# Will this change to a Trainium2 kernel pass its check?

The kernel runs 3 model parts in a row (jina, sd15, granite350) on the 8 cores of one Trainium2 chip. It is written with Tile and Bass and kept as a source tree under src/, which a build step joins into one file. The check builds it, runs it in the instruction-level simulator with the race detector on, and compares the outputs with a reference. The source before the change passes.

## The change

~~~diff
--- a/src/common/consts.py
+++ b/src/common/consts.py
@@ -25,11 +25,12 @@
     ])
 def make(k):
     c = k.const
-    with Section(k, "consts", c.eye_f, c.eye, c.ones, *c.eps.values()) as s:
+    with Section(k, "consts", c.eye_f, c.eye, *c.eps.values()) as s:
+        d = s.dve(k.dve.memset(c.ones[:], 1.0))
+        s.out(s.DVE, d, c.ones)
         for t in c.raw:
             d = s.dve(k.dve.memset(t[:], 0.0))
             s.out(s.DVE, d, t)
-        s.dve(k.dve.memset(c.ones[:], 1.0))
         for e, t in c.eps.items():
             s.dve(k.dve.memset(t[:], e))
         s.dve(k.dve.tensor_copy(out=c.eye[:], in_=c.eye_f[:]))
--- a/src/common/stream.py
+++ b/src/common/stream.py
@@ -3,10 +3,12 @@
         self.k = k
         self.rings = {"sp": [k.tc.alloc_semaphore(f"load_sp{i}") for i in range(10)], "act": [k.tc.alloc_semaphore(f"load_act{i}") for i in range(6)]}
         self.turn = {"sp": 0, "act": 0}
-    def load(self, name, loads, queue="sp"):
+    def load(self, name, loads, queue="sp", after=None):
         ring, done, total, own = self.rings[queue], {}, {}, {}
         engine = {"sp": self.k.sp, "act": self.k.act}[queue]
         with self.k.tc.tile_critical(name=name, done=done):
+            if after is not None:
+                engine.keepalive_nop([engine.lower_ap(after[:])])
             for tensor, dst, src in loads:
                 if tensor.name not in own:
                     own[tensor.name] = ring[self.turn[queue] % len(ring)], tensor
@@ -18,6 +20,8 @@
                 engine.dma_start(out=dst, in_=src).then_inc(sem, 16)
                 total[sem] = total.get(sem, 0) + 16
             last = {}
+            if after is not None:
+                last[own[loads[0][0].name][0]] = [after]
             for sem, tensor in own.values():
                 last.setdefault(sem, []).append(tensor)
             for sem, tensors in last.items():
--- /dev/null
+++ b/src/common/warm.py
@@ -0,0 +1,8 @@
+from src.common.section import Section
+def warm(k, bank, n):
+    ones = k.const.ones
+    with Section(k, "warm", ones, bank) as s:
+        for _ in range(n):
+            last = k.pe.matmul(bank[:, 0:512], lhsT=ones[:], rhs=ones[:].unsqueeze(1).to_broadcast([128, 4, 128]), start=True, stop=True)
+        s.pe(last)
+
--- a/src/granite/attend.py
+++ b/src/granite/attend.py
@@ -42,10 +42,14 @@
         p = s.act(k.act.activation(out=t.p_new[:], in_=new, func=ACT.Exp, scale=SCALE))
         k.pe.wait_ge(s.ACT, a)
         n = s.pe(mm.acc(k, sums, ((c.ones[:, 0:64], t.pt[:, parity].rearrange("p b h -> p (b h)")) for parity in range(2))))
-        for i in range(PAIRS):
-            b, h = divmod(i, KV)
-            at = HEADS * b + 4 * h
-            last = mm.acc(k, mix[:, at : at + 4], ((t.values[i // 16][:, i % 16, 64 * x : 64 * x + 64], t.pt[:, x, b, 4 * h : 4 * h + 4]) for x in range(2)))
+        for x in range(2):
+            for i in range(PAIRS):
+                b, h = divmod(i, KV)
+                at = HEADS * b + 4 * h
+                last = k.pe.matmul(
+                    mix[:, at : at + 4], lhsT=t.values[i // 16][:, i % 16, 64 * x : 64 * x + 64], rhs=t.pt[:, x, b, 4 * h : 4 * h + 4],
+                    start=x == 0 and i == 0, stop=x == 1, skip_group_check=True,
+                )
         _normalize(k, s, n, p, s.pe(last), mix, sums)
 def _maxima(k, s, at, turned, rows):
     t = k.granite
--- a/src/granite/load.py
+++ b/src/granite/load.py
@@ -6,14 +6,12 @@
     return [(part, part[:], src[:, STEP * i : STEP * i + STEP, :]) for i, part in enumerate(parts)]
 def _weight(k, w, name):
     return w, w[:], k.ins[f"granite350_w_{name}"][:, :].rearrange(TILED, p=128)
-def past_keys(k):
-    k.stream.load("g_load_keys", _past(k, "k", k.granite.past))
-def projections(k):
+def past_keys(k, after):
+    k.stream.load("g_load_keys", _past(k, "k", k.granite.past), after=after)
+def past_values(k, after):
+    k.stream.load("g_load_values", _past(k, "v", k.granite.values), after=after)
+def weights(k, names, after):
     t = k.granite
-    k.stream.load("g_load_qkv", [_weight(k, w, x) for w, x in ((t.wq, "q"), (t.wk, "k"), (t.wv, "v"), (t.wo, "o"))])
-def past_values(k):
-    k.stream.load("g_load_values", _past(k, "v", k.granite.values))
-def feed(k):
-    t = k.granite
-    k.stream.load("g_load_feed", [_weight(k, w, x) for w, x in ((t.w_gate, "gate"), (t.w_up, "up"), (t.w_down, "down"))])
+    tensors = {"q": t.wq, "k": t.wk, "v": t.wv, "o": t.wo, "gate": t.w_gate, "up": t.w_up, "down": t.w_down}
+    k.stream.load("g_load_w", [_weight(k, tensors[x], x) for x in names], after=after)
 
--- a/src/jina/attend.py
+++ b/src/jina/attend.py
@@ -21,11 +21,11 @@
     slots = p.part.slots
     return [SimpleNamespace(p=p, i=i, slot=slot, c=c, b=(first + 3 * i + c) % 2) for i, slot in enumerate(slots) for c in range(3)]
 def scores(k, u, bank):
-    t, b, eye = k.jina, u.b, k.const.eye
+    t, b = k.jina, u.b
     rows = slice(64, 128) if u.c == 1 else slice(0, 64)
     q, key = (t.q_c, t.k_c) if u.c == 2 else (t.q_ab, t.k_ab)
     both = lambda ap: ap.rearrange("p (a j) -> p a j", a=2)
-    with Section(k, "j_scores", q, key, t.bias[u.c], t.s[b], t.low[b], t.sum[b], t.inv[b], eye) as s:
+    with Section(k, "j_scores", q, key, t.bias[u.c], t.s[b], t.low[b]) as s:
         for lo, hi in ((0, 512), (512, 768)):
             last = k.pe.matmul(bank[:, lo:hi], lhsT=q[rows, 128 * u.slot : 128 * u.slot + 128], rhs=key[rows, lo:hi], start=True, stop=True)
         n = s.pe(last)
@@ -37,16 +37,15 @@
         s.out(s.DVE, d, bank)
         k.act.wait_ge(s.DVE, d)
         a = s.act(k.act.activation(out=t.p[b][:], in_=t.s[b][:], func=ACT.Exp, bias=t.low[b][:], scale=-1.0, accum_out=t.sum[b][:]))
-        s.out(s.ACT, a, t.p[b])
-        k.dve.wait_ge(s.ACT, a)
+        s.out(s.ACT, a, t.p[b], t.sum[b])
+def turn(k, u):
+    t, b, b4, b5 = k.jina, u.b, k.ps.b4, k.ps.b5
+    with Section(k, "j_turn", t.pt[b], t.sum[b], t.inv[b], k.const.eye) as s:
+        at = lambda j: slice(128 * j, 128 * j + 128)
         d = s.dve(k.dve.reciprocal(out=t.inv[b][:], in_=t.sum[b][:]))
         k.dve.wait_ge(s.DVE, d)
-        d = s.dve(k.dve.tensor_scalar(out=t.diag[b][:], in0=eye[:], scalar1=t.inv[b][:], scalar2=None, op0=ALU.mult))
-        s.out(s.DVE, d, t.diag[b])
-def turn(k, u):
-    t, b, b4, b5 = k.jina, u.b, k.ps.b4, k.ps.b5
-    with Section(k, "j_turn", t.pt[b]) as s:
-        at = lambda j: slice(128 * j, 128 * j + 128)
+        d = s.dve(k.dve.tensor_scalar(out=t.diag[b][:], in0=k.const.eye[:], scalar1=t.inv[b][:], scalar2=None, op0=ALU.mult))
+        k.pe.wait_ge(s.DVE, d)
         for j in range(4):
             last = mm.turn(k, b4[:, at(j)], t.p[b][:, at(j)], t.diag[b][:])
         n = s.pe(last)
--- a/src/jina/plan.py
+++ b/src/jina/plan.py
@@ -14,6 +14,7 @@
         _feed(p, r)
     t.xo = r.place("j_xo", [96, D])
     t.xo_t = r.place("j_xo_t", [128, TILES, 96], F32)
+    t.y_s = r.place("s_y", [32, 640])
     return t
 def _attention(t, r):
     t.x = [r.place(f"j_x{i}", [128, D]) for i in range(6)]
--- a/src/jina/qkv.py
+++ b/src/jina/qkv.py
@@ -2,13 +2,14 @@
 from src.common import mm, vectors
 from src.common.section import Section
 ACT, ALU = mybir.ActivationFunctionType, mybir.AluOpType
+def turn(k):
+    t = k.jina
+    with Section(k, "j_turn_x", *t.x, t.x_t, k.const.eye, k.ps.P0, k.ps.P1) as s:
+        _turn(k, s)
 def project(k):
-    t, ps, eye = k.jina, k.ps, k.const.eye
-    used = (*t.x, t.x_t, t.wq, t.wk, t.wv, t.k_ab, t.k_c, t.q_ab, t.q_c, t.v, eye, k.const.vec[0], ps.P0, ps.P1, ps.b4, ps.b5, ps.b6, ps.b7)
+    t, ps = k.jina, k.ps
+    used = (t.x_t, t.wq, t.wk, t.wv, t.k_ab, t.k_c, t.q_ab, t.q_c, t.v, k.const.vec[0], ps.P0, ps.P1, ps.b4, ps.b5, ps.b6, ps.b7)
     with Section(k, "j_qkv", *used) as s:
-        free = _turn(k, s)
-        for sem, at in free[-2:]:
-            k.pe.wait_ge(sem, at)
         _project(k, s)
 def _turn(k, s):
     t, free = k.jina, []
@@ -26,7 +27,6 @@
         else:
             k.dve.wait_ge(s.PE, n)
             free.append((s.DVE, s.dve(k.dve.tensor_copy(out=dst, in_=src))))
-    return free
 def _features(k, ps, w, lo, hi, n):
     t = k.jina
     for a in range(0, n, 512):
--- a/src/schedule.py
+++ b/src/schedule.py
@@ -1,5 +1,6 @@
 from src.common import consts, exchange, ffn, norm, rows_out, vectors
 from src.common.ctx import Ctx
+from src.common.warm import warm
 from src.granite import attend as g_attend
 from src.granite import config as granite
 from src.granite import feed as g_feed
@@ -44,16 +45,18 @@
     consts.load_own(k)
     vectors.load(k, name(jina.VECTORS)[:3], "act")
     ffn.table(k, ffn.LOGS)
+    warm(k, k.ps.b7, 10)
     vectors.load(k, name(jina.VECTORS)[3:], "sp")
     k.dve.memset(k.jina.wo_c[64:128], 0.0)
     j_load.own(k)
     s_load.memory(k)
     vectors.load(k, name(sd15.VECTORS + granite.VECTORS), "sp")
-    s_load.weights(k)
+    s_load.attention(k)
     g_keys.shift_table(k)
     j_attend.bias_tiles(k)
     for p in (k.jina.crit, k.jina.rest):
         k.dve.memset(p.mix[:], 0.0)
+    j_qkv.turn(k)
     vectors.make(k, 0, k.ps.b7)
     j_qkv.project(k)
 def _jina(k):
@@ -62,41 +65,40 @@
     a, b, c = j_attend.scores, j_attend.turn, j_attend.mix
     u = j_attend.units(crit, 0) + j_attend.units(rest, 3)
     a(k, u[0], ps.P0), a(k, u[1], ps.P1), b(k, u[0]), a(k, u[2], ps.P0), c(k, u[0])
-    b(k, u[1]), a(k, u[3], ps.P1), c(k, u[1]), b(k, u[2]), c(k, u[2])
+    b(k, u[1]), c(k, u[1]), b(k, u[2]), c(k, u[2])
     exchange.scatter(k, crit.mix_in[:], crit.mix[:])
     j_mixer.own_rows(k)
-    b(k, u[3]), a(k, u[4], ps.P0), c(k, u[3])
+    a(k, u[3], ps.P0), b(k, u[3]), a(k, u[4], ps.P0), c(k, u[3])
+    s_load.feed(k, crit.mix_in)
     j_mixer.project(k, crit)
-    b(k, u[4]), a(k, u[5], ps.P0)
     norm.layer(k, j_mixer.job(k, crit, "a"))
     exchange.gather(k, crit.all[:], crit.x1_b[:].rearrange(FLAT))
     ffn.table(k, ffn.TANH)
     j_mixer.add_bias(k, crit)
-    c(k, u[4]), b(k, u[5]), a(k, u[6], ps.P0), c(k, u[5]), b(k, u[6]), a(k, u[7], ps.P0), c(k, u[6])
+    b(k, u[4]), a(k, u[5], ps.P0), c(k, u[4]), b(k, u[5]), a(k, u[6], ps.P0), c(k, u[5])
     banks = (ps.P1[:, 0:512], 0), (ps.P1[:, 512:1024], 1), (ps.b6[:], 2)
     ffn.whole(k, j_mixer.net(k, crit), (ps.P1, ps.b6), banks)
     ffn.table(k, ffn.LOGS)
     exchange.scatter(k, crit.sums[:], crit.all[:])
-    b(k, u[7]), a(k, u[8], ps.P0), c(k, u[7]), b(k, u[8]), c(k, u[8])
-    g_load.past_keys(k)
-    g_load.projections(k)
+    b(k, u[6]), a(k, u[7], ps.P0), c(k, u[6]), b(k, u[7]), a(k, u[8], ps.P0), c(k, u[7])
+    vectors.make(k, 1, ps.b4)
     j_mixer.total(k, crit)
     norm.layer(k, j_mixer.job(k, crit, "m"))
 def _sd15(k):
     t, ps, rest = k.sd15, k.ps, k.jina.rest
     every, sums = t.all[:, :, 0:160], t.sums[:, :, 0:160]
+    b, c, u = j_attend.turn, j_attend.mix, j_attend.units(rest, 3)
     net = j_mixer.net(k, rest)
-    vectors.make(k, 1, ps.b4)
-    g_keys.rotation(k)
     norm.layer(k, s_own.first_job(k, k.jina.crit.y_t))
     exchange.gather(k, every, t.h[:].rearrange(FLAT))
+    b(k, u[5]), c(k, u[5])
     exchange.scatter(k, rest.mix_in[:], rest.mix[:])
     s_own.residual(k, k.jina.crit.y_t)
     s_memory.make(k)
-    rows_out.turn(k, k.jina.crit.y_t, k.jina.crit.y, 6, 32, ps.P0)
+    g_keys.rotation(k)
     s_own.scores(k)
+    g_load.past_keys(k, t.qk)
     j_mixer.project(k, rest)
-    g_load.feed(k)
     s_own.values(k)
     exchange.scatter(k, sums, every)
     norm.layer(k, j_mixer.job(k, rest, "a"))
@@ -104,47 +106,59 @@
     exchange.gather(k, t.cross[:], t.pack[:])
     s_cross.total(k)
     norm.layer(k, s_cross.job(k, "c"))
+    ffn.table(k, ffn.TANH)
     s_cross.add_bias(k, "sd15_b_co")
-    g_keys.turn(k, 0)
-    s_cross.attend(k)
+    s_cross.scores(k)
+    g_load.weights(k, "qkv", t.cross_q)
+    ffn.part_gate(k, net, 0)
+    s_cross.values(k)
+    ffn.table(k, ffn.LOGS)
     s_cross.project(k)
+    ffn.part_up(k, net, 0)
     norm.layer(k, s_cross.job(k, "m"))
     exchange.gather(k, every, t.h[:].rearrange(FLAT))
     ffn.table(k, ffn.TANH)
     s_cross.add_bias(k, "sd15_b_down")
     j_mixer.add_bias(k, rest)
-    g_load.past_values(k)
-    ffn.part_gate(k, net, 0), ffn.part_up(k, net, 0)
+    g_keys.turn(k, 0), g_keys.turn(k, 1), g_keys.turn(k, 2), g_keys.turn(k, 3)
+    g_load.weights(k, "o", t.all)
     ffn.whole(k, s_feed.net(k), (ps.P1, ps.b6, ps.b7), ((ps.b7[:], 0), (ps.P1[:, 0:512], 0), (ps.P1[:, 512:1024], 1)))
     exchange.scatter(k, sums, every)
-    ffn.part_gate(k, net, 1), ffn.part_up(k, net, 1), ffn.part_gate(k, net, 2), ffn.part_up(k, net, 2)
+    ffn.part_gate(k, net, 1), ffn.part_up(k, net, 1)
     ffn.table(k, ffn.LOGS)
+    g_load.past_values(k, t.sums)
     s_feed.total(k)
 def _granite(k):
     t, ps, rest, crit = k.granite, k.ps, k.jina.rest, k.jina.crit
     every, sums = t.all[:, :, 0:128], t.sums[:, :, 0:128]
     net = j_mixer.net(k, rest)
-    for i in range(1, 8):
-        g_keys.turn(k, i)
     g_project.start(k, k.sd15.y_t)
     norm.rms(k, g_project.job(k, "a"))
+    g_keys.turn(k, 4), g_keys.turn(k, 5)
+    g_project.project(k)
+    ffn.table(k, ffn.TANH)
+    ffn.part_gate(k, net, 2), ffn.part_up(k, net, 2)
+    g_keys.turn(k, 6), g_keys.turn(k, 7)
+    g_load.weights(k, ("gate", "up", "down"), t.prod)
     for m in range(6):
         ffn.part_down(k, net, m)
     exchange.scatter(k, rest.sums[:], rest.all[:])
+    g_attend.attend(k)
+    ffn.table(k, ffn.LOGS)
+    rows_out.turn(k, crit.y_t, crit.y, 6, 32, ps.P0)
     rows_out.send(k, "j_crit", crit.y, 32, 768, k.outs[0][0:256, :])
     rows_out.turn(k, k.sd15.y_t, k.sd15.y, 5, 32, ps.P0)
-    g_project.project(k)
-    rows_out.send(k, "s", k.sd15.y, 32, 640, k.outs[1][:, :])
-    g_attend.attend(k)
-    j_mixer.total(k, rest)
-    norm.layer(k, j_mixer.job(k, rest, "m"))
     g_feed.out_project(k)
     norm.rms(k, g_project.job(k, "m"))
     exchange.gather(k, every, t.h[:].rearrange(FLAT))
     ffn.table(k, ffn.TANH)
-    rows_out.turn(k, rest.y_t, rest.y, 6, 64, ps.P0)
+    j_mixer.total(k, rest)
     ffn.whole(k, g_feed.net(k), (ps.P1, ps.b6, ps.b7), ((ps.b6[:], 0), (ps.b7[:], 0)))
     exchange.scatter(k, sums, every)
+    ffn.table(k, ffn.LOGS)
+    norm.layer(k, j_mixer.job(k, rest, "m"))
+    rows_out.turn(k, rest.y_t, rest.y, 6, 64, ps.P0)
+    rows_out.send(k, "s", k.sd15.y, 32, 640, k.outs[1][:, :])
     rows_out.send(k, "j_rest", rest.y, 64, 768, k.outs[0][256:768, :])
     g_feed.total(k)
     rows_out.turn(k, t.y_t, t.y, 8, 16, ps.P0)
--- a/src/sd15/cross.py
+++ b/src/sd15/cross.py
@@ -27,25 +27,29 @@
     t, bank = k.sd15, k.ps.P1
     with Section(k, "s_total_own", t.sums, t.x, k.const.eye, bank) as s:
         _added(k, s, bank[:, 0:FLAT], s.pe(ffn.total(k, t.sums[:, :, 0:FLAT], bank[:, 0:FLAT])))
-def attend(k):
+def _head(ap, h):
+    return ap[:, ROWS * h : ROWS * h + ROWS]
+def scores(k):
     t, ps = k.sd15, k.ps
     one, two = ps.P1[:, 0:512], ps.P1[:, 512:1024]
-    used = (t.h, t.wcq, t.cross, t.cross_q, t.cross_mix, t.p, t.pt, *t.diag, t.low, t.neg, t.sum, t.inv, k.const.eye, ps.P1, ps.b6)
-    with Section(k, "s_cross", *used) as s:
-        head = lambda ap, h: ap[:, ROWS * h : ROWS * h + ROWS]
+    with Section(k, "s_cross", t.h, t.wcq, t.cross, t.cross_q, t.low, t.neg, t.sum, t.inv, k.const.eye, ps.P1) as s:
         for h in range(HEADS):
-            last = mm.acc(k, head(one[0:WIDTH], h), ((t.wcq[:, f, WIDTH * h : WIDTH * h + WIDTH], t.h[:, f, :]) for f in range(TILES)))
+            last = mm.acc(k, _head(one[0:WIDTH], h), ((t.wcq[:, f, WIDTH * h : WIDTH * h + WIDTH], t.h[:, f, :]) for f in range(TILES)))
         n = s.pe(last)
         k.act.wait_ge(s.PE, n)
         a = s.act(k.act.copy(out=t.cross_q[:], in_=one[0:WIDTH, 0 : HEADS * ROWS]))
         k.pe.wait_ge(s.ACT, a)
         for h in range(HEADS):
             g, j = divmod(h, 4)
-            last = k.pe.matmul(two[32 * j : 32 * j + 32, MEM * g : MEM * g + MEM], lhsT=head(t.cross_q, h), rhs=t.cross[0:WIDTH, h, 0:MEM], start=True, stop=True, tile_position=(0, 32 * j))
+            last = k.pe.matmul(two[32 * j : 32 * j + 32, MEM * g : MEM * g + MEM], lhsT=_head(t.cross_q, h), rhs=t.cross[0:WIDTH, h, 0:MEM], start=True, stop=True, tile_position=(0, 32 * j))
         n = s.pe(last)
         a, d = softmax.rows(k, s, two[:, 0 : 2 * MEM].rearrange("p (g n) -> p g n", g=2), t.p[:, :, 0:MEM], t, 2, SCALE, n)
-        k.pe.wait_ge(s.ACT, a)
-        k.pe.wait_ge(s.DVE, d)
+        s.out(s.ACT, a, t.p)
+        s.out(s.DVE, d, *t.diag)
+def values(k):
+    t, ps = k.sd15, k.ps
+    mix = ps.P1[0:WIDTH, 0 : HEADS * ROWS]
+    with Section(k, "s_cross_values", t.cross, t.cross_mix, t.p, t.pt, *t.diag, ps.P1, ps.b6) as s:
         for g in range(2):
             last = mm.turn(k, ps.b6[:, 128 * g : 128 * g + 128], t.p[:, g, 0:MEM], t.diag[g][:])
         n = s.pe(last)
@@ -53,10 +57,10 @@
         a = s.act(k.act.copy(out=t.pt[:, 0], in_=ps.b6[:, 0:256]))
         k.pe.wait_ge(s.ACT, a)
         for h in range(HEADS):
-            last = k.pe.matmul(head(one[0:WIDTH], h), lhsT=t.cross[:, h, MEM : MEM + WIDTH], rhs=t.pt[:, 0, 32 * h : 32 * h + 32], start=True, stop=True)
+            last = k.pe.matmul(_head(mix, h), lhsT=t.cross[:, h, MEM : MEM + WIDTH], rhs=t.pt[:, 0, 32 * h : 32 * h + 32], start=True, stop=True)
         n = s.pe(last)
         k.act.wait_ge(s.PE, n)
-        s.act(k.act.copy(out=t.cross_mix[:], in_=one[0:WIDTH, 0 : HEADS * ROWS]))
+        s.act(k.act.copy(out=t.cross_mix[:], in_=mix))
 def project(k):
     t, bank = k.sd15, k.ps.P1
     with Section(k, "s_project", t.wco, t.cross_mix, t.x, bank) as s:
--- a/src/sd15/load.py
+++ b/src/sd15/load.py
@@ -4,14 +4,18 @@
     loads = [(t.mem, t.mem[:], ins["sd15_mem"][:, :])]
     loads += [(w, w[:], ins[f"sd15_w_{x}"][:, :].rearrange(TILED, p=128)) for w, x in ((t.wck, "ck"), (t.wcv, "cv"))]
     k.stream.load("s_load_memory", loads)
-def weights(k):
+def _weight(k, w, x):
+    return w, w[:], k.ins[f"sd15_w_{x}"][:, :].rearrange(TILED, p=128)
+def attention(k):
     t, ins = k.sd15, k.ins
-    weight = lambda w, x: (w, w[:], ins[f"sd15_w_{x}"][:, :].rearrange(TILED, p=128))
-    down = ins["sd15_w_down"]
     k.stream.load("s_load", [
-        weight(t.wq, "q"), weight(t.wk, "k"), weight(t.wv, "v"), (t.wo, t.wo[:], ins["sd15_w_o"][:, :]),
-        weight(t.wcq, "cq"), (t.wco, t.wco[:], ins["sd15_w_co"][:, :].rearrange("(h e) c -> e h c", h=8)),
-        weight(t.w_gate, "gate"), weight(t.w_up, "up"),
+        _weight(k, t.wq, "q"), _weight(k, t.wk, "k"), _weight(k, t.wv, "v"), (t.wo, t.wo[:], ins["sd15_w_o"][:, :]),
+        _weight(k, t.wcq, "cq"), (t.wco, t.wco[:], ins["sd15_w_co"][:, :].rearrange("(h e) c -> e h c", h=8)),
+    ])
+def feed(k, after):
+    t, down = k.sd15, k.ins["sd15_w_down"]
+    k.stream.load("s_load_feed", [
+        _weight(k, t.w_gate, "gate"), _weight(k, t.w_up, "up"),
         (t.w_down, t.w_down[:, 0:2, :], down[0:256, :].rearrange(TILED, p=128)), (t.w_down, t.w_down[0:64, 2, :], down[256:320, :]),
-    ])
+    ], after=after)
 
--- a/src/sd15/plan.py
+++ b/src/sd15/plan.py
@@ -2,7 +2,7 @@
 from src.common.arena import F32
 from src.sd15.config import D, HEADS, KEYS, MEM, ROWS, TILES, WIDTH
 def place(arena, jina):
-    t = SimpleNamespace(all=jina.crit.all, sums=jina.crit.sums, big=jina.crit.big, hid=jina.crit.hid, y=jina.crit.y)
+    t = SimpleNamespace(all=jina.crit.all, sums=jina.crit.sums, big=jina.crit.big, hid=jina.crit.hid, y=jina.y_s)
     w = arena.region("sd15_weights")
     t.wcq, t.wco = w.place("s_wcq", [128, TILES, D]), w.place("s_wco", [WIDTH, HEADS, D])
     t.wq, t.wk, t.wv = (w.place(f"s_w{x}", [128, TILES, WIDTH]) for x in "qkv")
~~~

## Review

The diff adds an "after" tile to stream.load, with a keepalive_nop on the queue's engine and an entry of that tile in done under the first load's semaphore. Does the full text of src/common/stream.py show how the waits, the ring semaphores and the done table order the loads?

~~~text
$ cat -n src/common/stream.py | sed -n '1,60p'
1	class Stream:
2	    def __init__(self, k):
3	        self.k = k
4	        self.rings = {"sp": [k.tc.alloc_semaphore(f"load_sp{i}") for i in range(10)], "act": [k.tc.alloc_semaphore(f"load_act{i}") for i in range(6)]}
5	        self.turn = {"sp": 0, "act": 0}
6	    def load(self, name, loads, queue="sp"):
7	        ring, done, total, own = self.rings[queue], {}, {}, {}
8	        engine = {"sp": self.k.sp, "act": self.k.act}[queue]
9	        with self.k.tc.tile_critical(name=name, done=done):
10	            for tensor, dst, src in loads:
11	                if tensor.name not in own:
12	                    own[tensor.name] = ring[self.turn[queue] % len(ring)], tensor
13	                    self.turn[queue] += 1
14	                    sem = own[tensor.name][0]
15	                    if sem in total:
16	                        engine.wait_ge(sem, total[sem])
17	                sem = own[tensor.name][0]
18	                engine.dma_start(out=dst, in_=src).then_inc(sem, 16)
19	                total[sem] = total.get(sem, 0) + 16
20	            last = {}
21	            for sem, tensor in own.values():
22	                last.setdefault(sem, []).append(tensor)
23	            for sem, tensors in last.items():
24	                done[(sem, total[sem])] = [t[:] for t in tensors]
~~~

In src/common/stream.py lines 7 to 24 the first load of each tensor takes the next ring semaphore, a repeat of a semaphore is waited on only inside one critical section, and done goes to tile_critical. The diff also places s_y in src/jina/plan.py in a region r; which region is that, and which tiles precede it there?

~~~text
$ cat -n src/jina/plan.py | sed -n '1,75p'
1	from types import SimpleNamespace
2	from src.common.arena import F32
3	from src.jina.config import CRIT, D, HIDDEN, REST, TILES
4	def place(arena):
5	    t = SimpleNamespace(crit=SimpleNamespace(part=CRIT), rest=SimpleNamespace(part=REST))
6	    _attention(t, arena.region("jina_attn"))
7	    w = arena.region("jina_weights")
8	    t.wo_ab, t.wo_c = (w.place(f"j_wo_{x}", [128, 4, D]) for x in ("ab", "c"))
9	    t.w_gate, t.w_up = (w.place(f"j_w_{x}", [128, TILES, HIDDEN]) for x in ("gate", "up"))
10	    t.w_down = w.place("j_w_down", [128, HIDDEN // 128, D])
11	    r = arena.region("jina_rows")
12	    for p in (t.crit, t.rest):
13	        _rows(p, r)
14	        _feed(p, r)
15	    t.xo = r.place("j_xo", [96, D])
16	    t.xo_t = r.place("j_xo_t", [128, TILES, 96], F32)
17	    return t
18	def _attention(t, r):
19	    t.x = [r.place(f"j_x{i}", [128, D]) for i in range(6)]
20	    t.x_t = r.place("j_x_t", [128, TILES, D])
21	    t.wq, t.wk, t.wv = (r.place(f"j_w{x}", [128, TILES, 192]) for x in "qkv")
22	    t.gap = r.place("j_gap", [128, 2, 640], F32)
23	    t.slope = r.place("j_slope", [128, 3], F32)
24	    t.slope_b = r.place("j_slope_b", [128, 3])
25	    t.bias = [r.place(f"j_bias{c}", [128, 2, 640], F32) for c in range(3)]
26	    t.k_ab, t.k_c = r.place("j_k_ab", [128, D]), r.place("j_k_c", [64, D])
27	    t.q_ab, t.q_c = r.place("j_q_ab", [128, 384]), r.place("j_q_c", [64, 384])
28	    t.v = r.place("j_v", [128, 6, 192])
29	    t.s = [r.place(f"j_s{i}", [128, D], F32) for i in range(2)]
30	    t.p = [r.place(f"j_p{i}", [128, D]) for i in range(2)]
31	    t.pt = [r.place(f"j_pt{i}", [128, D]) for i in range(2)]
32	    t.diag = [r.place(f"j_diag{i}", [128, 128]) for i in range(2)]
33	    t.low, t.sum, t.inv = ([r.place(f"j_{x}{i}", [128, 1], F32) for i in range(2)] for x in ("low", "sum", "inv"))
34	def _rows(p, r):
35	    n, rows = p.part.name, p.part.rows
36	    p.mix = r.place(f"j_mix_{n}", [128, 8, rows])
37	    p.mix_in = r.place(f"j_mix_in_{n}", [128, 8, rows])
38	    p.x1 = r.place(f"j_x1_{n}", [128, TILES, rows], F32)
39	    p.x1_b = r.place(f"j_x1_b_{n}", [128, TILES, rows])
40	    p.all = r.place(f"j_all_{n}", [128, 8, TILES * rows])
41	    p.sums = r.place(f"j_sums_{n}", [128, 8, TILES * rows])
42	    p.y_t = r.place(f"j_y_t_{n}", [128, TILES, rows])
43	    p.y = r.place(f"j_y_{n}", [rows, D])
44	    p.z, p.c, p.w = (r.place(f"j_{x}_{n}", [128, TILES, rows], F32) for x in "zcw")
45	    p.z_b, p.q = (r.place(f"j_{x}_{n}", [128, TILES, rows]) for x in ("z_b", "q"))
46	    p.r = r.place(f"j_r_{n}", [128, 2, rows], F32)
47	def _feed(p, r):
48	    n, rows = p.part.name, p.part.count
49	    p.big = [[r.place(f"j_f{i}{j}_{n}", [128, rows], F32) for i in range(3)] for j in range(2 if rows == 256 else 1)]
50	    p.hid = [r.place(f"j_hid{m}_{n}", [128, rows]) for m in range(3)]
~~~

The plan shows that s_y would lie in jina_rows behind j_xo_t at lines 15 to 16 and that jina_attn holds the p, diag, sum and inv tiles at lines 30 to 33. Where are regions and their placement set, and where do semaphores and the def of out stand over src?

~~~text
$ grep -rnE 'def region|def place|region\(|alias|over\(|\.free|def out|tile_critical|alloc_semaphore|keepalive|release|alloc_sbuf|def load' src
src/common/section.py:5:        self._body = k.tc.tile_critical(name=name, done=self.done)
src/common/section.py:14:    def out(self, sem, count, *tensors):
src/common/ctx.py:8:        self.sems = [tc.alloc_semaphore(f"{x}_count") for x in ("pe", "act", "dve", "pool")]
src/common/arena.py:28:    def place(self, name, shape, dtype=BF16):
src/common/arena.py:35:        return self.arena.nc.alloc_sbuf_tensor_at(name, list(shape), dtype, offset=self.arena.base + self.start + at)
src/common/arena.py:40:        nc.alloc_sbuf_tensor("arena", [128, SIZE], mybir.dt.uint8)
src/common/arena.py:46:        self.consts = self.region("const")
src/common/arena.py:47:    def region(self, name, skip=0):
src/common/stream.py:4:        self.rings = {"sp": [k.tc.alloc_semaphore(f"load_sp{i}") for i in range(10)], "act": [k.tc.alloc_semaphore(f"load_act{i}") for i in range(6)]}
src/common/stream.py:6:    def load(self, name, loads, queue="sp"):
src/common/stream.py:9:        with self.k.tc.tile_critical(name=name, done=done):
src/common/consts.py:6:def place(arena):
src/common/consts.py:15:def load(k):
src/common/consts.py:19:def load_own(k):
src/common/vectors.py:13:def load(k, names, queue):
src/jina/plan.py:4:def place(arena):
src/jina/plan.py:6:    _attention(t, arena.region("jina_attn"))
src/jina/plan.py:7:    w = arena.region("jina_weights")
src/jina/plan.py:11:    r = arena.region("jina_rows")
src/sd15/plan.py:4:def place(arena, jina):
src/sd15/plan.py:6:    w = arena.region("sd15_weights")
src/sd15/plan.py:12:    m = arena.region("sd15_memory")
src/sd15/plan.py:17:    _rows(t, arena.region("sd15_rows"))
src/build.py:158:def load(name):
src/build.py:181:    def place(name):
src/granite/feed.py:11:def out_project(k):
src/granite/plan.py:4:def place(arena, jina):
src/granite/plan.py:6:    t.wq = arena.region("granite_wq").place("g_wq", [128, TILES, D])
src/granite/plan.py:7:    w = arena.region("granite_wkv")
src/granite/plan.py:9:    f = arena.region("granite_feed")
src/granite/plan.py:12:    past, keys, values = (arena.region(f"granite_{x}") for x in ("past", "keys", "values"))
src/granite/plan.py:17:    t.wo = arena.region("granite_wo").place("g_wo", [128, TILES, D])
src/granite/plan.py:18:    r = arena.region("granite_rotation")
src/granite/plan.py:21:    _rows(t, arena.region("granite_rows"))
~~~

The list places the region and place code in src/common/arena.py at lines 28 to 47 and the granite tiles in several regions of their own. Which byte ranges do jina_attn, jina_rows, sd15_rows and the granite regions take, does s_y still fit, and which of them overlap?

~~~text
$ cat -n src/common/arena.py | sed -n '1,60p'
1	from types import SimpleNamespace
2	from concourse import mybir
3	F32, BF16 = mybir.dt.float32, mybir.dt.bfloat16
4	SIZE = 207 * 1024
5	BANK = 512
6	KB = 1024
7	MAP = {
8	    "const": (0, 6),
9	    "jina_weights": (6, 27),
10	    "granite_feed": (6, 12),
11	    "jina_rows": (33, 60),
12	    "jina_attn": (93, 66),
13	    "granite_past": (93, 16),
14	    "granite_wq": (109, 16),
15	    "granite_wo": (125, 16),
16	    "granite_wkv": (141, 8),
17	    "sd15_rows": (149, 10),
18	    "sd15_weights": (159, 30),
19	    "granite_values": (159, 16),
20	    "granite_rows": (176, 13),
21	    "granite_rotation": (205, 2),
22	    "granite_keys": (189, 16),
23	    "sd15_memory": (189, 6),
24	}
25	class Region:
26	    def __init__(self, arena, start, size):
27	        self.arena, self.start, self.size, self.used = arena, start, size, 0
28	    def place(self, name, shape, dtype=BF16):
29	        nbytes = 4 if dtype == F32 else 2
30	        for n in shape[1:]:
31	            nbytes *= n
32	        at = self.used
33	        self.used = -(-(at + nbytes) // 32) * 32
34	        assert self.used <= self.size, f"{name}: {self.used} bytes, the region has {self.size}"
35	        return self.arena.nc.alloc_sbuf_tensor_at(name, list(shape), dtype, offset=self.arena.base + self.start + at)
36	class Arena:
37	    def __init__(self, nc):
38	        self.nc = nc
39	        self.base = -(-nc.sbuf_base // 32) * 32
40	        nc.alloc_sbuf_tensor("arena", [128, SIZE], mybir.dt.uint8)
41	        self.ps = SimpleNamespace()
42	        for i in range(2):
43	            setattr(self.ps, f"P{i}", nc.alloc_psum_tensor(f"P{i}", [128, 2 * BANK], F32))
44	        for i in range(4, 8):
45	            setattr(self.ps, f"b{i}", nc.alloc_psum_tensor(f"b{i}", [128, BANK], F32))
46	        self.consts = self.region("const")
47	    def region(self, name, skip=0):
48	        start, size = (int(n * KB) for n in MAP[name])
49	        assert start + size <= SIZE, name
50	        return Region(self, start + skip, size - skip)
~~~

The map at lines 7 to 24 of src/common/arena.py puts sd15_rows at 149 to 159 KB, within jina_attn at 93 to 159 KB, and the diff moves the last j_turn and j_mix behind sd15's first norm. Which tiles does src/sd15/plan.py place in sd15_rows, and at which offsets against j_p0?

~~~text
$ cat -n src/sd15/plan.py | sed -n '1,60p'
1	from types import SimpleNamespace
2	from src.common.arena import F32
3	from src.sd15.config import D, HEADS, KEYS, MEM, ROWS, TILES, WIDTH
4	def place(arena, jina):
5	    t = SimpleNamespace(all=jina.crit.all, sums=jina.crit.sums, big=jina.crit.big, hid=jina.crit.hid, y=jina.crit.y)
6	    w = arena.region("sd15_weights")
7	    t.wcq, t.wco = w.place("s_wcq", [128, TILES, D]), w.place("s_wco", [WIDTH, HEADS, D])
8	    t.wq, t.wk, t.wv = (w.place(f"s_w{x}", [128, TILES, WIDTH]) for x in "qkv")
9	    t.wo = w.place("s_wo", [WIDTH, D])
10	    t.w_gate, t.w_up = (w.place(f"s_w_{x}", [128, TILES, 320]) for x in ("gate", "up"))
11	    t.w_down = w.place("s_w_down", [128, 3, D])
12	    m = arena.region("sd15_memory")
13	    t.mem, t.mem_t = m.place("s_mem", [128, 768]), m.place("s_mem_t", [128, 6, 128])
14	    t.wck, t.wcv = (m.place(f"s_wc{x}", [128, 6, WIDTH]) for x in "kv")
15	    t.pack = m.place("s_pack", [128, MEM + WIDTH])
16	    t.cross = arena.consts.place("s_cross", [128, 8, MEM + WIDTH])
17	    _rows(t, arena.region("sd15_rows"))
18	    return t
19	def _rows(t, r):
20	    t.x = r.place("s_x", [128, TILES, ROWS], F32)
21	    t.c, t.w = (r.place(f"s_{x}", [128, TILES, ROWS], F32) for x in "cw")
22	    t.h, t.q, t.z_b, t.y_t = (r.place(f"s_{x}", [128, TILES, ROWS]) for x in ("h", "q", "z_b", "y_t"))
23	    t.r = r.place("s_r", [128, 2, ROWS], F32)
24	    t.qk, t.v_t = r.place("s_qk", [WIDTH, 2 * KEYS]), r.place("s_v_t", [WIDTH, KEYS])
25	    t.v = r.place("s_v", [128, 2, WIDTH])
26	    t.p, t.pt = r.place("s_p", [128, 2, KEYS]), r.place("s_pt", [128, 2, KEYS])
27	    t.diag = [r.place(f"s_diag{i}", [128, 128]) for i in range(2)]
28	    t.low, t.neg, t.sum, t.inv = (r.place(f"s_{x}", [128, 2], F32) for x in ("low", "neg", "sum", "inv"))
29	    t.mix = r.place("s_mix", [WIDTH, KEYS])
30	    t.cross_q, t.cross_mix = (r.place(f"s_cross_{x}", [WIDTH, HEADS * ROWS]) for x in ("q", "mix"))
~~~

Lines 20 to 27 of src/sd15/plan.py put s_x, s_c, s_w, s_h, s_q, s_z_b and s_y_t first in sd15_rows, where j_p0 would likely lie too. Hazard opened: the norm overwrites j_p0 before the last j_turn reads it. Which lines fix D, TILES, ROWS, REST.slots, and where does first_job stand?

~~~text
$ grep -rnE '^(D|HEADS|KEYS|MEM|ROWS|TILES|WIDTH|HIDDEN|CRIT|REST)\b|^[A-Z, ]+ = [0-9]|def first_job|def units|SimpleNamespace\(x=|slots|def layer|rows=|return .*job|job = ' src
src/common/norm.py:38:def layer(k, j):
src/common/arena.py:4:SIZE = 207 * 1024
src/common/arena.py:5:BANK = 512
src/common/arena.py:6:KB = 1024
src/common/vectors.py:35:def column(k, name, i=0, rows=128):
src/jina/config.py:2:D, TILES, HIDDEN, HEAD = 768, 6, 384, 64
src/jina/config.py:3:EPS = 1e-05
src/jina/config.py:18:    def __init__(self, name, first, count, slots):
src/jina/config.py:19:        self.name, self.first, self.count, self.slots = name, first, count, slots
src/jina/config.py:21:CRIT = Part("crit", 0, 256, (0,))
src/jina/config.py:22:REST = Part("rest", 256, 512, (1, 2))
src/jina/attend.py:20:def units(p, first):
src/jina/attend.py:21:    slots = p.part.slots
src/jina/attend.py:22:    return [SimpleNamespace(p=p, i=i, slot=slot, c=c, b=(first + 3 * i + c) % 2) for i, slot in enumerate(slots) for c in range(3)]
src/sd15/config.py:2:D, TILES, HEADS, WIDTH, ROWS, KEYS, MEM = 640, 5, 8, 80, 32, 256, 128
src/sd15/config.py:3:EPS, SCALE = 1e-05, 0.111803399
src/sd15/own.py:7:def first_job(k, y0):
src/granite/config.py:2:D, TILES, B, KV, GROUP, HEADS, HEAD, PAST, PAIRS = 1024, 8, 16, 4, 4, 16, 64, 256, 64
src/granite/config.py:3:EPS, SCALE, RESIDUAL = 1e-06, 0.0625, 0.263
~~~

The sd15 plan shows the tiles that the norm may write at the head of sd15_rows. The diff calls norm.layer with s_own.first_job before the last j_turn. Which tiles of the job does src/common/norm.py write, and on which engines?

~~~text
$ cat -n src/common/norm.py | sed -n '1,50p'
1	from concourse import mybir
2	from src.common import mm, vectors
3	from src.common.section import Section
4	ACT, ALU = mybir.ActivationFunctionType, mybir.AluOpType
5	def _sums(k, ps, x, tiles):
6	    return mm.acc(k, ps, ((k.const.ones[:], x[:, m, :]) for m in range(tiles)))
7	def _wide(ap, j):
8	    return ap.unsqueeze(1).to_broadcast([128, j.tiles, j.n])
9	def center(k, j):
10	    t, mean = j.t, j.bank[:, 0 : j.n]
11	    with Section(k, "center", *j.src, t.c, t.w, t.q, j.bank, k.const.ones, vectors.tile_of(k, j.gain)) as s:
12	        p = s.pe(_sums(k, mean, j.z_b, j.tiles))
13	        k.dve.wait_ge(s.PE, p)
14	        d = s.dve(k.dve.scalar_tensor_tensor(out=t.c[:], in0=_wide(mean, j), scalar=-1.0 / j.dim, in1=j.z, op0=ALU.mult, op1=ALU.add))
15	        k.act.wait_ge(s.DVE, d)
16	        s.act(k.act.activation(out=t.q[:], in_=t.c[:], func=ACT.Square))
17	        k.dve.wait_ge(s.DVE, d)
18	        s.dve(k.dve.tensor_tensor(out=t.w[:], in0=t.c[:], in1=vectors.columns(k, j.gain, j.tiles, j.n), op=ALU.mult))
19	def _inverse(k, s, j, at=None):
20	    t, var = j.t, j.bank[:, 0 : j.n]
21	    if at:
22	        k.pe.wait_ge(s.ACT, at)
23	    p = s.pe(_sums(k, var, t.q, j.tiles))
24	    k.act.wait_ge(s.PE, p)
25	    a = s.act(k.act.activation(out=t.r[:, 0], in_=var, func=ACT.Ln, bias=k.const.eps[j.eps][:], scale=1.0 / j.dim))
26	    k.act.wait_ge(s.ACT, a)
27	    return s.act(k.act.activation(out=t.r[:, 1], in_=t.r[:, 0], func=ACT.Exp, scale=-0.5))
28	def finish(k, j):
29	    t = j.t
30	    with Section(k, "finish", t.w, t.q, t.r, t.c, j.bank, k.const.ones, k.const.eps[j.eps], vectors.tile_of(k, j.bias)) as s:
31	        a = _inverse(k, s, j)
32	        k.dve.wait_ge(s.ACT, a)
33	        d = s.dve(k.dve.tensor_tensor(out=t.c[:], in0=t.w[:], in1=_wide(t.r[:, 1], j), op=ALU.mult))
34	        k.dve.wait_ge(s.DVE, d)
35	        for out, tensor in j.outs:
36	            d = s.dve(k.dve.tensor_tensor(out=out, in0=t.c[:], in1=vectors.columns(k, j.bias, j.tiles, j.n), op=ALU.add))
37	            s.out(s.DVE, d, tensor)
38	def layer(k, j):
39	    center(k, j)
40	    finish(k, j)
41	def rms(k, j):
42	    t = j.t
43	    with Section(k, "rms", *j.src, t.w, t.q, t.r, j.bank, k.const.ones, k.const.eps[j.eps], vectors.tile_of(k, j.gain)) as s:
44	        a = s.act(k.act.activation(out=t.q[:], in_=j.z, func=ACT.Square))
45	        d = s.dve(k.dve.tensor_tensor(out=t.w[:], in0=j.z, in1=vectors.columns(k, j.gain, j.tiles, j.n), op=ALU.mult))
46	        a = _inverse(k, s, j, a)
47	        k.dve.wait_ge(s.ACT, a)
48	        k.dve.wait_ge(s.DVE, d)
49	        (out, tensor), = j.outs
50	        d = s.dve(k.dve.tensor_tensor(out=out, in0=t.w[:], in1=_wide(t.r[:, 1], j), op=ALU.mult))
~~~

In src/common/norm.py lines 10 to 18 list c, w and q, and DVE writes t.w and ACT t.q. Unit 8 has b = (3 + 3 + 2) % 2 = 0 from REST slots (1, 2). Does first_job in src/sd15/own.py at line 7 hand over sd15's own c, w, q and h?

~~~text
$ cat -n src/sd15/own.py | sed -n '1,50p'
1	from types import SimpleNamespace
2	from concourse import mybir
3	from src.common import mm, softmax, vectors
4	from src.common.section import Section
5	from src.sd15.config import D, EPS, KEYS, ROWS, SCALE, TILES, WIDTH
6	ALU = mybir.AluOpType
7	def first_job(k, y0):
8	    t = k.sd15
9	    rows = y0[:, 0:TILES, :]
10	    return SimpleNamespace(
11	        z=rows, z_b=rows, src=(y0,), bank=k.ps.b6, t=t, tiles=TILES, n=ROWS, dim=D, gain="sd15_g_a", bias="sd15_b_a", eps=EPS,
12	        outs=[(t.h[:], t.h)],
13	    )
14	def residual(k, y0):
15	    t = k.sd15
16	    with Section(k, "s_residual", y0, t.x, k.const.vec[1]) as s:
17	        s.dve(k.dve.tensor_tensor(out=t.x[:], in0=y0[:, 0:TILES, :], in1=vectors.columns(k, "sd15_b_o", TILES, ROWS), op=ALU.add))
18	def _every(k):
19	    return k.sd15.all[:, :, 0 : TILES * ROWS].rearrange("p r (m i) -> p m r i", m=TILES)
20	def scores(k):
21	    t, ps, every = k.sd15, k.ps, _every(k)
22	    used = (t.all, t.wq, t.wk, t.wv, t.qk, t.v_t, t.low, t.neg, t.sum, t.inv, k.const.eye, ps.P1, ps.b6)
23	    one, two = ps.P1[:, 0:512], ps.P1[:, 512:1024]
24	    with Section(k, "s_scores", *used) as s:
25	        for i, w in enumerate((t.wq, t.wk)):
26	            last = mm.acc(k, one[0:WIDTH, KEYS * i : KEYS * i + KEYS], ((w[:, f, :], every[:, f]) for f in range(TILES)))
27	        n = s.pe(last)
28	        k.act.wait_ge(s.PE, n)
29	        a = s.act(k.act.copy(out=t.qk[:], in_=one[0:WIDTH]))
30	        n = s.pe(mm.acc(k, two[0:WIDTH, 0:KEYS], ((t.wv[:, f, :], every[:, f]) for f in range(TILES))))
31	        k.dve.wait_ge(s.PE, n)
32	        s.dve(k.dve.tensor_copy(out=t.v_t[:], in_=two[0:WIDTH, 0:KEYS]))
33	        k.pe.wait_ge(s.ACT, a)
34	        for i in range(2):
35	            last = k.pe.matmul(ps.b6[:, KEYS * i : KEYS * i + KEYS], lhsT=t.qk[:, 128 * i : 128 * i + 128], rhs=t.qk[:, KEYS : 2 * KEYS], start=True, stop=True)
36	        n = s.pe(last)
37	        a, d = softmax.rows(k, s, ps.b6[:].rearrange("p (g n) -> p g n", g=2), t.p[:], t, 2, SCALE, n)
38	        s.out(s.ACT, a, t.p)
39	        s.out(s.DVE, d, *t.diag)
40	def values(k):
41	    t, ps, every = k.sd15, k.ps, _every(k)
42	    used = (t.all, t.wo, t.v_t, t.v, t.p, t.pt, *t.diag, t.mix, k.const.eye, ps.P1, ps.b6, ps.b7)
43	    one, two = ps.P1[:, 0:512], ps.P1[:, 512:1024]
44	    with Section(k, "s_values", *used) as s:
45	        for i in range(2):
46	            last = mm.turn(k, ps.b7[:, WIDTH * i : WIDTH * i + WIDTH], t.v_t[:, 128 * i : 128 * i + 128], k.const.eye[0:WIDTH, 0:WIDTH])
47	        n = s.pe(last)
48	        k.act.wait_ge(s.PE, n)
49	        s.act(k.act.copy(out=t.v[:].rearrange("p i e -> p (i e)"), in_=ps.b7[:, 0 : 2 * WIDTH]))
50	        for i, bank in enumerate((one, two)):
~~~

The diff moves the reciprocal and the diag from j_scores to j_turn, so that for buffer 0 j_turn reads sum0 and p0 and writes pt0. Which Section and out lines in src/jina/attend.py name t.p, and is there any line by which j_p0 stays reserved until the turn?

~~~text
$ cat -n src/jina/attend.py | sed -n '20,80p'
20	def units(p, first):
21	    slots = p.part.slots
22	    return [SimpleNamespace(p=p, i=i, slot=slot, c=c, b=(first + 3 * i + c) % 2) for i, slot in enumerate(slots) for c in range(3)]
23	def scores(k, u, bank):
24	    t, b, eye = k.jina, u.b, k.const.eye
25	    rows = slice(64, 128) if u.c == 1 else slice(0, 64)
26	    q, key = (t.q_c, t.k_c) if u.c == 2 else (t.q_ab, t.k_ab)
27	    both = lambda ap: ap.rearrange("p (a j) -> p a j", a=2)
28	    with Section(k, "j_scores", q, key, t.bias[u.c], t.s[b], t.low[b], t.sum[b], t.inv[b], eye) as s:
29	        for lo, hi in ((0, 512), (512, 768)):
30	            last = k.pe.matmul(bank[:, lo:hi], lhsT=q[rows, 128 * u.slot : 128 * u.slot + 128], rhs=key[rows, lo:hi], start=True, stop=True)
31	        n = s.pe(last)
32	        k.dve.wait_ge(s.PE, n)
33	        d = s.dve(k.dve.tensor_tensor_reduce(
34	            out=both(t.s[b][:]), in0=both(bank[:, 0:768]), in1=t.bias[u.c][:, :, window(u.slot)],
35	            scale=-1.0, scalar=3.0e38, op0=ALU.add, op1=ALU.min, accum_out=t.low[b][:],
36	        ))
37	        s.out(s.DVE, d, bank)
38	        k.act.wait_ge(s.DVE, d)
39	        a = s.act(k.act.activation(out=t.p[b][:], in_=t.s[b][:], func=ACT.Exp, bias=t.low[b][:], scale=-1.0, accum_out=t.sum[b][:]))
40	        s.out(s.ACT, a, t.p[b])
41	        k.dve.wait_ge(s.ACT, a)
42	        d = s.dve(k.dve.reciprocal(out=t.inv[b][:], in_=t.sum[b][:]))
43	        k.dve.wait_ge(s.DVE, d)
44	        d = s.dve(k.dve.tensor_scalar(out=t.diag[b][:], in0=eye[:], scalar1=t.inv[b][:], scalar2=None, op0=ALU.mult))
45	        s.out(s.DVE, d, t.diag[b])
46	def turn(k, u):
47	    t, b, b4, b5 = k.jina, u.b, k.ps.b4, k.ps.b5
48	    with Section(k, "j_turn", t.pt[b]) as s:
49	        at = lambda j: slice(128 * j, 128 * j + 128)
50	        for j in range(4):
51	            last = mm.turn(k, b4[:, at(j)], t.p[b][:, at(j)], t.diag[b][:])
52	        n = s.pe(last)
53	        k.act.wait_ge(s.PE, n)
54	        a = s.act(k.act.copy(out=t.pt[b][:, 0:512], in_=b4[:]))
55	        for j in range(2):
56	            last = mm.turn(k, b5[:, at(j)], t.p[b][:, at(4 + j)], t.diag[b][:])
57	        n = s.pe(last)
58	        s.out(s.PE, n, t.p[b], t.diag[b])
59	        k.dve.wait_ge(s.PE, n)
60	        d = s.dve(k.dve.tensor_copy(out=t.pt[b][:, 512:768], in_=b5[:, 0:256]))
61	        s.out(s.ACT, a, b4)
62	        s.out(s.DVE, d, b5)
63	def mix(k, u):
64	    t, b, p, bank = k.jina, u.b, u.p, k.ps.b7
65	    with Section(k, "j_mix", t.v, *([k.const.vec[0], p.mix] if u.c == 2 else [])) as s:
66	        rows = slice(64, 128) if u.c == 1 else slice(0, 64)
67	        out = bank[0:64, 128:256] if u.c == 2 else bank[rows, 0:128]
68	        n = s.pe(mm.acc(k, out, ((t.v[:, j, 64 * u.c : 64 * u.c + 64], t.pt[b][:, 128 * j : 128 * j + 128]) for j in range(6))))
69	        s.out(s.PE, n, t.pt[b])
70	        if u.c < 2:
71	            return s.out(s.PE, n, bank)
72	        half = p.part.half
73	        blocks = 128 // half
74	        dst = p.mix[:, blocks * u.i : blocks * (u.i + 1), :]
75	        view = lambda rows, at: bank[0:rows, at : at + 128].rearrange("p (s i) -> p s i", i=half)
76	        k.act.wait_ge(s.PE, n)
77	        s.act(k.act.activation(out=dst[:, :, 0:half], in_=view(128, 0), func=ACT.Identity, bias=vectors.column(k, "jina_b_v", 0, 128)))
78	        a = s.act(k.act.activation(out=dst[0:64, :, half : 2 * half], in_=view(64, 128), func=ACT.Identity, bias=vectors.column(k, "jina_b_v", 1, 64)))
79	        s.out(s.ACT, a, bank)
~~~

Section goes through tile_critical of Tile, as src/common/section.py line 5 showed. How does the library order raw tensors that overlap, and does the simulator report a read of bytes which another tensor has overwritten?

~~~text
$ grep -rnE 'stale|overwritten|uninit|now belongs|owner|def tile_critical|overlap|OutOfDate|unwritten|clobber' lib/concourse
(library or docs, not printed)
~~~

src/jina/attend.py lines 39 and 51 write and read t.p[b]; lines 28 and 48 list no t.p. j_p0 takes bytes 154176 to 155712; s_w takes 153856 to 154496, s_h goes to 154816, s_q to 155136. What do the docs say of placed tensors sharing bytes, and of a matmul start flag in a bank?

~~~text
$ grep -rnE 'alloc_sbuf_tensor_at|another tensor|same bytes|share.* (bytes|memory)|uninitiali[sz]ed|stale|start=True|skip_group_check|pending.zero|keepalive_nop' docs
(library or docs, not printed)
~~~

The grep showed 02-tile.md line 154 treating tensors that alloc_sbuf_tensor_at placed on shared bytes under different names as aliases, line 64 naming the simulator as reporter, and 02-psum.md line 14 giving a start the whole bank in the quadrants that its matmul writes. How do 02-tile.md lines 150 to 180 order aliases, and what do they say of a read after an alias was written?

~~~text
$ cat -n docs/trainium-docs/programming-models/02-tile.md | sed -n '148,182p'
(library or docs, not printed)
~~~

Lines 154 to 160 of 02-tile.md showed aliases ordered like overlapping accesses to one tensor at a section's edges; they name no simulator report, while line 64 does so for another kind of read. Does the check report the read of j_p0 after sd15's norm?

## Verdict

1. Change: the diff leaves j_scores of unit 8 in _jina but moves its j_turn and j_mix into _sd15, behind norm.layer(first_job) and the gather. Before, both preceded that norm.
2. Unit: REST slots (1, 2) and attend.py line 22 give b = (3 + 3 + 2) % 2 = 0, so ACT writes j_p0 at line 39 and PE reads it at lines 51 and 56.
3. Bytes: jina_attn starts at 93 KB and sd15_rows at 149 KB. The plan's sizes put j_p0 at 95232 + 58944 = 154176 to 155712. s_w takes 152576 + 1280 = 153856 to 154496, s_h 154496 to 154816, s_q 154816 to 155136.
4. Firing: own.py lines 10 to 12 hand t and t.h to the norm; norm.py writes t.q at line 16, t.w at line 18 and t.h at line 36. These overwrite j_p0 before the moved j_turn reads it.
5. Order: 02-tile.md line 154 has Tile order accesses to aliases of different names as if they overlapped in one tensor, both for code that stands in no body and where a body begins or ends, so no race is likely; the order keeps the wrong owner. The simulator likely reports a bad read.
6. Closed: jina_rows ends at 59904 + 1280 = 61184 of 61440 with s_y. The mix start flag covers the bank's written quadrants (02-psum.md line 14), likely enough for attend.
7. Open, weighed lower: the new after releases in stream.py, the split feed loads, warm, and the queue order; their far sides were not read.

Forecast: bad read.

## The check

~~~text
tile_stack_jina_sd15_granite350.py: 35 modules, 1406 lines
E   concourse.bass_interp.WorkerFailure: Worker process crashed during simulation: 1 (exit code 1), 2 (exit code 1), 3 (exit code 1), 4 (exit code 1), 5 (exit code 1), 6 (exit code 1), 7 (exit code 1), 8 (exit code 1)
E   Worker 1 raised RuntimeError: Attempt to read data for sbuf tensor timed_kernel/j_p0_127 (id: 40) accessed memory that's potentially conflicting with
E     - timed_kernel/s_w_207 (debug: Some(OpDebugInfo(OpDebugInfoData { op_name: None, tensorizer_id: None, filename: Some("tile_stack_jina_sd15_granite350.py"), lineno: Some(38), bass_funcname: Some("common_arena__Region.place"), kernel_name: Some("test_tile_stack_jina_sd15_granite350:timed_kernel"), 
E    [len(self.mem_ids) = 182]
E   caused by RuntimeError: in instruction I-1267: OpDebugInfo(OpDebugInfoData { op_name: None, tensorizer_id: None, filename: Some("tile_stack_jina_sd15_granite350.py"), lineno: Some(188), bass_funcname: Some("common_mm__turn"), kernel_name: Some("test_tile_stack_jina_sd15_granite350:timed_kernel"), 
E   (The other workers' errors are in this exception's `raised`, and on stderr.)
1 failed
~~~

## Finding the cause

The check answered that a j_p0 read in mm.turn met s_w at I-1267. The cure is likely to put other jina_attn tiles under the sd15 head. In src/schedule.py, which work stands between the last j_scores and the last j_mix, and when do granite loads write over jina_attn?

~~~text
$ cat -n src/schedule.py | sed -n '60,138p'
60	    vectors.make(k, 0, k.ps.b7)
61	    j_qkv.project(k)
62	def _jina(k):
63	    t, ps = k.jina, k.ps
64	    crit, rest = t.crit, t.rest
65	    a, b, c = j_attend.scores, j_attend.turn, j_attend.mix
66	    u = j_attend.units(crit, 0) + j_attend.units(rest, 3)
67	    a(k, u[0], ps.P0), a(k, u[1], ps.P1), b(k, u[0]), a(k, u[2], ps.P0), c(k, u[0])
68	    b(k, u[1]), c(k, u[1]), b(k, u[2]), c(k, u[2])
69	    exchange.scatter(k, crit.mix_in[:], crit.mix[:])
70	    j_mixer.own_rows(k)
71	    a(k, u[3], ps.P0), b(k, u[3]), a(k, u[4], ps.P0), c(k, u[3])
72	    s_load.feed(k, crit.mix_in)
73	    j_mixer.project(k, crit)
74	    norm.layer(k, j_mixer.job(k, crit, "a"))
75	    exchange.gather(k, crit.all[:], crit.x1_b[:].rearrange(FLAT))
76	    ffn.table(k, ffn.TANH)
77	    j_mixer.add_bias(k, crit)
78	    b(k, u[4]), a(k, u[5], ps.P0), c(k, u[4]), b(k, u[5]), a(k, u[6], ps.P0), c(k, u[5])
79	    banks = (ps.P1[:, 0:512], 0), (ps.P1[:, 512:1024], 1), (ps.b6[:], 2)
80	    ffn.whole(k, j_mixer.net(k, crit), (ps.P1, ps.b6), banks)
81	    ffn.table(k, ffn.LOGS)
82	    exchange.scatter(k, crit.sums[:], crit.all[:])
83	    b(k, u[6]), a(k, u[7], ps.P0), c(k, u[6]), b(k, u[7]), a(k, u[8], ps.P0), c(k, u[7])
84	    vectors.make(k, 1, ps.b4)
85	    j_mixer.total(k, crit)
86	    norm.layer(k, j_mixer.job(k, crit, "m"))
87	def _sd15(k):
88	    t, ps, rest = k.sd15, k.ps, k.jina.rest
89	    every, sums = t.all[:, :, 0:160], t.sums[:, :, 0:160]
90	    b, c, u = j_attend.turn, j_attend.mix, j_attend.units(rest, 3)
91	    net = j_mixer.net(k, rest)
92	    norm.layer(k, s_own.first_job(k, k.jina.crit.y_t))
93	    exchange.gather(k, every, t.h[:].rearrange(FLAT))
94	    b(k, u[5]), c(k, u[5])
95	    exchange.scatter(k, rest.mix_in[:], rest.mix[:])
96	    s_own.residual(k, k.jina.crit.y_t)
97	    s_memory.make(k)
98	    g_keys.rotation(k)
99	    s_own.scores(k)
100	    g_load.past_keys(k, t.qk)
101	    j_mixer.project(k, rest)
102	    s_own.values(k)
103	    exchange.scatter(k, sums, every)
104	    norm.layer(k, j_mixer.job(k, rest, "a"))
105	    exchange.gather(k, rest.all[:], rest.x1_b[:].rearrange(FLAT))
106	    exchange.gather(k, t.cross[:], t.pack[:])
107	    s_cross.total(k)
108	    norm.layer(k, s_cross.job(k, "c"))
109	    ffn.table(k, ffn.TANH)
110	    s_cross.add_bias(k, "sd15_b_co")
111	    s_cross.scores(k)
112	    g_load.weights(k, "qkv", t.cross_q)
113	    ffn.part_gate(k, net, 0)
114	    s_cross.values(k)
115	    ffn.table(k, ffn.LOGS)
116	    s_cross.project(k)
117	    ffn.part_up(k, net, 0)
118	    norm.layer(k, s_cross.job(k, "m"))
119	    exchange.gather(k, every, t.h[:].rearrange(FLAT))
120	    ffn.table(k, ffn.TANH)
121	    s_cross.add_bias(k, "sd15_b_down")
122	    j_mixer.add_bias(k, rest)
123	    g_keys.turn(k, 0), g_keys.turn(k, 1), g_keys.turn(k, 2), g_keys.turn(k, 3)
124	    g_load.weights(k, "o", t.all)
125	    ffn.whole(k, s_feed.net(k), (ps.P1, ps.b6, ps.b7), ((ps.b7[:], 0), (ps.P1[:, 0:512], 0), (ps.P1[:, 512:1024], 1)))
126	    exchange.scatter(k, sums, every)
127	    ffn.part_gate(k, net, 1), ffn.part_up(k, net, 1)
128	    ffn.table(k, ffn.LOGS)
129	    g_load.past_values(k, t.sums)
130	    s_feed.total(k)
131	def _granite(k):
132	    t, ps, rest, crit = k.granite, k.ps, k.jina.rest, k.jina.crit
133	    every, sums = t.all[:, :, 0:128], t.sums[:, :, 0:128]
134	    net = j_mixer.net(k, rest)
135	    g_project.start(k, k.sd15.y_t)
136	    norm.rms(k, g_project.job(k, "a"))
137	    g_keys.turn(k, 4), g_keys.turn(k, 5)
138	    g_project.project(k)
~~~

src/schedule.py line 83 holds the last j_scores, line 92 the norm and line 94 the last j_turn; line 112 starts the q, k and v weights later, and g_keys.turn comes from line 123. Which sizes does src/granite/plan.py place over jina_attn, and does any granite tile lie there that is written before line 94?

~~~text
$ cat -n src/granite/plan.py | sed -n '1,50p'
1	from types import SimpleNamespace
2	from src.common.arena import F32
3	from src.granite.config import B, D, HEADS, KV, PAIRS, TILES
4	def place(arena, jina):
5	    t = SimpleNamespace(all=jina.crit.all, sums=jina.crit.sums, big=jina.crit.big, hid=jina.crit.hid)
6	    t.wq = arena.region("granite_wq").place("g_wq", [128, TILES, D])
7	    w = arena.region("granite_wkv")
8	    t.wk, t.wv = (w.place(f"g_w{x}", [128, TILES, 256]) for x in "kv")
9	    f = arena.region("granite_feed")
10	    t.w_gate, t.w_up = (f.place(f"g_w_{x}", [128, TILES, 256]) for x in ("gate", "up"))
11	    t.w_down = f.place("g_w_down", [128, 2, D])
12	    past, keys, values = (arena.region(f"granite_{x}") for x in ("past", "keys", "values"))
13	    cut = lambda r, x: [r.place(f"g_{x}{i}", [128, PAIRS // 4, 128]) for i in range(4)]
14	    t.past = cut(past, "past")
15	    t.keys = cut(keys, "keys")
16	    t.values = cut(values, "values")
17	    t.wo = arena.region("granite_wo").place("g_wo", [128, TILES, D])
18	    r = arena.region("granite_rotation")
19	    t.rot, t.shift = r.place("g_rot", [128, 128]), r.place("g_shift", [128, 128], F32)
20	    t.q2 = r.place("g_q2", [128, 2, B, HEADS])
21	    _rows(t, arena.region("granite_rows"))
22	    return t
23	def _rows(t, r):
24	    t.x, t.w = (r.place(f"g_{x}", [128, TILES, B], F32) for x in "xw")
25	    t.q, t.h, t.mix, t.y_t = (r.place(f"g_{x}", [128, TILES, B]) for x in ("q", "h", "mix", "y_t"))
26	    t.r = r.place("g_r", [128, 2, B], F32)
27	    t.qkv = r.place("g_qkv", [128, 12, B])
28	    t.k_new, t.v_new = (r.place(f"g_{x}_new", [64, B, KV], F32) for x in "kv")
29	    t.prod = r.place("g_prod", [64, B * HEADS])
30	    t.st, t.pt = r.place("g_st", [128, 512]), r.place("g_pt", [128, 2, B, HEADS])
31	    t.diag = [r.place(f"g_diag{i}", [128, 128]) for i in range(2)]
32	    t.low, t.high = r.place("g_low", [128, 2], F32), r.place("g_high", [128, 2])
33	    t.p_new, t.inv, t.add = (r.place(f"g_{x}", [64, B * HEADS], F32) for x in ("p_new", "inv", "add"))
34	    t.y = r.place("g_y", [B, D])
~~~

src/granite/plan.py lines 6 to 20 place weights and past keys in their own regions; the schedule lines read and the diff show their loads after line 94, and rotation lies at 205 KB outside jina_attn. Which lines over src write or read the jina tiles t.p, t.s, t.pt, t.low, t.sum and t.diag, so that a swap of the order of placement is safe?

~~~text
$ grep -rnE 't\.(s|p|pt|diag|low|sum|inv)\[|jina\.(s|p|pt|diag|low|sum|inv)\b|\*t\.(s|p|pt)\b' src
src/common/softmax.py:5:    d = s.dve(k.dve.tensor_reduce(out=t.low[:], in_=scores, axis=AX.X, op=ALU.max))
src/common/softmax.py:7:    d = s.dve(k.dve.tensor_scalar(out=t.neg[:], in0=t.low[:], scalar1=-scale, scalar2=None, op0=ALU.mult))
src/common/softmax.py:11:        a = s.act(k.act.activation(out=p[:, g, :], in_=scores[:, g, :], func=ACT.Exp, bias=t.neg[:, one], scale=scale, accum_out=t.sum[:, one]))
src/common/softmax.py:13:    d = s.dve(k.dve.reciprocal(out=t.inv[:], in_=t.sum[:]))
src/common/softmax.py:18:        d = s.dve(k.dve.tensor_scalar(out=t.diag[g][:], in0=k.const.eye[:], scalar1=t.inv[:, g : g + 1], scalar2=None, op0=ALU.mult))
src/jina/attend.py:28:    with Section(k, "j_scores", q, key, t.bias[u.c], t.s[b], t.low[b]) as s:
src/jina/attend.py:34:            out=both(t.s[b][:]), in0=both(bank[:, 0:768]), in1=t.bias[u.c][:, :, window(u.slot)],
src/jina/attend.py:35:            scale=-1.0, scalar=3.0e38, op0=ALU.add, op1=ALU.min, accum_out=t.low[b][:],
src/jina/attend.py:39:        a = s.act(k.act.activation(out=t.p[b][:], in_=t.s[b][:], func=ACT.Exp, bias=t.low[b][:], scale=-1.0, accum_out=t.sum[b][:]))
src/jina/attend.py:40:        s.out(s.ACT, a, t.p[b], t.sum[b])
src/jina/attend.py:43:    with Section(k, "j_turn", t.pt[b], t.sum[b], t.inv[b], k.const.eye) as s:
src/jina/attend.py:45:        d = s.dve(k.dve.reciprocal(out=t.inv[b][:], in_=t.sum[b][:]))
src/jina/attend.py:47:        d = s.dve(k.dve.tensor_scalar(out=t.diag[b][:], in0=k.const.eye[:], scalar1=t.inv[b][:], scalar2=None, op0=ALU.mult))
src/jina/attend.py:50:            last = mm.turn(k, b4[:, at(j)], t.p[b][:, at(j)], t.diag[b][:])
src/jina/attend.py:53:        a = s.act(k.act.copy(out=t.pt[b][:, 0:512], in_=b4[:]))
src/jina/attend.py:55:            last = mm.turn(k, b5[:, at(j)], t.p[b][:, at(4 + j)], t.diag[b][:])
src/jina/attend.py:57:        s.out(s.PE, n, t.p[b], t.diag[b])
src/jina/attend.py:59:        d = s.dve(k.dve.tensor_copy(out=t.pt[b][:, 512:768], in_=b5[:, 0:256]))
src/jina/attend.py:67:        n = s.pe(mm.acc(k, out, ((t.v[:, j, 64 * u.c : 64 * u.c + 64], t.pt[b][:, 128 * j : 128 * j + 128]) for j in range(6))))
src/jina/attend.py:68:        s.out(s.PE, n, t.pt[b])
src/sd15/cross.py:46:        a, d = softmax.rows(k, s, two[:, 0 : 2 * MEM].rearrange("p (g n) -> p g n", g=2), t.p[:, :, 0:MEM], t, 2, SCALE, n)
src/sd15/cross.py:54:            last = mm.turn(k, ps.b6[:, 128 * g : 128 * g + 128], t.p[:, g, 0:MEM], t.diag[g][:])
src/sd15/cross.py:57:        a = s.act(k.act.copy(out=t.pt[:, 0], in_=ps.b6[:, 0:256]))
src/sd15/cross.py:60:            last = k.pe.matmul(_head(mix, h), lhsT=t.cross[:, h, MEM : MEM + WIDTH], rhs=t.pt[:, 0, 32 * h : 32 * h + 32], start=True, stop=True)
src/sd15/own.py:37:        a, d = softmax.rows(k, s, ps.b6[:].rearrange("p (g n) -> p g n", g=2), t.p[:], t, 2, SCALE, n)
src/sd15/own.py:52:                last = mm.turn(k, bank[:, 128 * g : 128 * g + 128], t.p[:, g, 128 * i : 128 * i + 128], t.diag[g][:])
src/sd15/own.py:56:                a = s.act(k.act.copy(out=t.pt[:, 0], in_=one[:, 0:KEYS]))
src/sd15/own.py:59:                d = s.dve(k.dve.tensor_copy(out=t.pt[:, 1], in_=two[:, 0:KEYS]))
src/sd15/own.py:63:        n = s.pe(mm.acc(k, mix, ((t.v[:, i, :], t.pt[:, i]) for i in range(2))))
src/granite/attend.py:34:                last = k.pe.matmul(scores[:, at : at + 128], lhsT=c.ones[:], rhs=t.diag[g][:], start=False, stop=True, skip_group_check=True)
src/granite/attend.py:37:            last = k.pe.matmul(new[:, 128 * g : 128 * g + 128], lhsT=c.ones[:, 0:64], rhs=t.diag[g][:], start=False, stop=True, skip_group_check=True)
src/granite/attend.py:40:        a = s.act(k.act.activation(out=t.pt[:].rearrange("p a b h -> p (a b h)"), in_=scores[:], func=ACT.Exp, scale=SCALE))
src/granite/attend.py:44:        n = s.pe(mm.acc(k, sums, ((c.ones[:, 0:64], t.pt[:, parity].rearrange("p b h -> p (b h)")) for parity in range(2))))
src/granite/attend.py:50:                    mix[:, at : at + 4], lhsT=t.values[i // 16][:, i % 16, 64 * x : 64 * x + 64], rhs=t.pt[:, x, b, 4 * h : 4 * h + 4],
src/granite/attend.py:57:    d = s.dve(k.dve.tensor_reduce(out=t.low[:], in_=turned.rearrange("p (g n) -> p g n", g=2), axis=AX.X, op=ALU.max))
src/granite/attend.py:59:    d = s.dve(k.dve.tensor_tensor(out=t.high[:], in0=t.low[:], in1=rows, op=ALU.max))
src/granite/attend.py:61:    d = s.dve(k.dve.tensor_scalar(out=t.low[:], in0=t.high[:], scalar1=-1.0, scalar2=None, op0=ALU.mult))
src/granite/attend.py:64:        s.dve(k.dve.tensor_scalar(out=t.diag[g][:], in0=k.const.eye[:], scalar1=t.low[:, g : g + 1], scalar2=None, op0=ALU.mult))
src/granite/attend.py:74:    e = s.dve(k.dve.reciprocal(out=t.inv[:], in_=t.p_new[:]))
src/granite/attend.py:80:        s.dve(k.dve.tensor_tensor(out=t.mix[64 * w : 64 * w + 64], in0=pick(t.add[:]), in1=pick(t.inv[:]), op=ALU.mult))
~~~

The granite key turns from line 123 of src/schedule.py run while sd15 tiles live. Which sections and tiles does src/granite/keys.py use?

~~~text
$ grep -rnE 'def |Section\(|out=|used =|k\.const\.|dma' src/granite/keys.py
6:def turn(k, i):
7:    t, eye, ps = k.granite, k.const.eye, k.ps
10:    with Section(k, "g_keys", past, keys, eye, *banks) as s:
19:                s.act(k.act.copy(out=dst, in_=bank))
22:                s.dve(k.dve.tensor_copy(out=dst, in_=bank))
23:def shift_table(k):
29:def rotation(k):
32:    with Section(k, "g_rotation", t.rot, t.shift, t.q2, c.eye, c.vec[1]) as s:
33:        d = s.dve(k.dve.tensor_scalar(out=t.shift[:], in0=t.shift[:], scalar1=sin, scalar2=None, op0=ALU.mult))
35:        s.dve(k.dve.scalar_tensor_tensor(out=t.rot[:], in0=c.eye[:], scalar=cos, in1=t.shift[:], op0=ALU.mult, op1=ALU.add))
~~~

The greps showed src/jina/attend.py lines 34 and 39 as the uses of t.s, each inside j_scores, and t.p live until line 55; g_keys works on past, keys, eye and banks. After j_p moves ahead of j_s, does the check still find a read of another tensor's bytes?

The message names a read of j_p0 that meets bytes last written through s_w, in mm.turn. Line 83 of src/schedule.py runs the last j_scores, with b = 0, and ACT fills j_p0 (attend.py line 39). The diff moved its j_turn to line 94, behind norm.layer(first_job) at line 92. The region map overlaps: j_p0 takes bytes 95232 + 58944 = 154176 to 155712, s_w takes 152576 + 1280 = 153856 to 154496. DVE writes t.w in center, then PE reads j_p0. With j_p ahead of j_s, j_p takes 148032 to 151104, ahead of sd15_rows at 152576, and j_s, which is read within j_scores, takes 151104 to 157248 beneath the sd15 tiles that the norm writes.

~~~diff
--- a/src/jina/plan.py
+++ b/src/jina/plan.py
@@ -27,8 +27,8 @@
     t.k_ab, t.k_c = r.place("j_k_ab", [128, D]), r.place("j_k_c", [64, D])
     t.q_ab, t.q_c = r.place("j_q_ab", [128, 384]), r.place("j_q_c", [64, 384])
     t.v = r.place("j_v", [128, 6, 192])
+    t.p = [r.place(f"j_p{i}", [128, D]) for i in range(2)]
     t.s = [r.place(f"j_s{i}", [128, D], F32) for i in range(2)]
-    t.p = [r.place(f"j_p{i}", [128, D]) for i in range(2)]
     t.pt = [r.place(f"j_pt{i}", [128, D]) for i in range(2)]
     t.diag = [r.place(f"j_diag{i}", [128, 128]) for i in range(2)]
     t.low, t.sum, t.inv = ([r.place(f"j_{x}{i}", [128, 1], F32) for i in range(2)] for x in ("low", "sum", "inv"))
~~~

The read of j_p0 should find its own bytes, since the sd15 norm then writes over j_s, which is dead by line 92. The kernel likely passes; the after releases and the queue order were not proven and could still fail.

~~~text
tile_stack_jina_sd15_granite350.py: 35 modules, 1406 lines
Relative error of output 0 in the simulator: 3.980e-03
Relative error of output 1 in the simulator: 7.099e-03
Relative error of output 2 in the simulator: 7.398e-03
1 passed
~~~

The fix was run again with one part left out at a time (lines of the changed kernel):
- src/jina/plan.py:30: needed; without it: E   AttributeError: 'types.SimpleNamespace' object has no attribute 'p'. Did you mean: 'pt'?
- src/jina/plan.py:31: needed; without it: E   AssertionError: j_pt1: 68160 bytes, the region has 67584

## Why

In src/schedule.py the change kept the last j_scores in _jina at line 83 but put its j_turn at line 94, behind the sd15 norm at line 92. That unit uses buffer 0, and j_p0 (bytes 154176 to 155712) overlapped s_w (153856 to 154496). The norm's DVE write of t.w therefore fell between the ACT write of j_p0 and its PE read. The check's message bears this out: in mm.turn the read of j_p0 conflicted with s_w. Placing j_p ahead of j_s in src/jina/plan.py, with the new order kept, passed. No run restored only the old order.

Here a jina tile on bytes that the sd15 norm writes held where its last read preceded that norm (j_p0 before the change, j_s after the fix), and failed where the norm wrote between its write and read.

Read before the verdict: src/common/stream.py:1-60, src/jina/plan.py:1-75, src/common/arena.py:1-60, src/sd15/plan.py:1-60, src/common/norm.py:1-50, src/sd15/own.py:1-50, src/jina/attend.py:20-80, docs/trainium-docs/programming-models/02-tile.md:148-182.
